# Will this change to a Trainium2 kernel pass its check?

The kernel runs 3 model parts in a row (fastc, vitl, phimoe) on the 8 cores of one Trainium2 chip. It is written with Tile and Bass and kept as a source tree under src/, which a build step joins into one file. The check builds it, runs it in the instruction-level simulator with the race detector on, and compares the outputs with a reference. The source before the change passes.

## The change

~~~diff
--- a/src/schedule.py
+++ b/src/schedule.py
@@ -67,7 +67,7 @@
     stream.start(15, behind=(v.mix_got,))
     own = Own(m, v)
     with opened(m, [h.last_got[:, :, :]], 1, "last") as cc:
-        project(m, v, h)
+        project(m, v, h, own)
         last_to_all(m, h, cc)
     with opened(m, [h.shares[:, :, :]], 1) as cc:
         last_mlp(m, v, h, own)
--- a/src/vitl/last.py
+++ b/src/vitl/last.py
@@ -6,7 +6,6 @@
     nc, pe, act, dve, rows = m.nc, m.pe, m.act, m.dve, slice(LAST, LAST + ROWS)
     with section(m, "vl_last") as done:
         own.begin(done)
-        own.up(12)
         ps = [m.arena.bank(6)[:, ROWS * j : ROWS * j + ROWS] for j in range(4)]
         for j in range(4):
             for k in range(8):
--- a/src/vitl/mlp.py
+++ b/src/vitl/mlp.py
@@ -13,12 +13,13 @@
     def use(self, tick, *tensors):
         for t in tensors:
             self.used[tick[0], id(t)] = tick, t
-    def up(self, n):
+    def up(self, n, hT={}):
         m, v, nc = self.m, self.v, self.m.nc
         for t in range(self.t, self.t + n):
             b, w = self.banks.take(), v.up[t // 8]
             ps = m.arena.bank(b)[:, 0:128]
             for i, k in enumerate(in_turn(8)):
+                m.pe.wait(hT.get(k))
                 last = nc.tensor.matmul(ps, lhsT=w[:, k, t % 8 * 128 : t % 8 * 128 + 128], rhs=v.hT[:, k, :], start=i == 0, stop=i == 7)
             ready = m.pe.did(last)
             m.act.wait(ready)
--- a/src/vitl/project.py
+++ b/src/vitl/project.py
@@ -29,7 +29,7 @@
             last = nc.tensor.matmul(ps, lhsT=v.mixT[:, k, :], rhs=v.wo[:, k, cols], start=False, stop=n == 7)
         v.norm.part(m, 0, c, ps, pe.did(last))
     return x
-def project(m, v, h):
+def project(m, v, h, own):
     nc, pe, act, dve, s = m.nc, m.pe, m.act, m.dve, v.norm
     with section(m, "vl_project") as done:
         turner = Turner(m, done, v.mixT, 128)
@@ -42,15 +42,19 @@
         done.at(pe.now(), s.xn[0])
         done.at(act.now(), s.xn[0], v.shift, *s.own(), m.arena.pairs[2])
         ticks = turner.scaled(v.hT, 8, lambda k: v.cols("g_m", k), lambda k: v.cols("b_m", k))
-        keep_warm(m, 5)
+        done.at(ticks[3], v.cols.cols)
+        done.at(ticks[7], v.cols.cols)
+        keep_warm(m, 2)
         dve.wait(ticks[3], ticks[7])
         sent = dve.did(nc.vector.tensor_copy(out=h.last_send[:, :, :], in_=v.hT[:, :, LAST : LAST + ROWS]))
         done.at(sent, h.last_send)
         for ps, cols in x:
             dve.did(nc.vector.tensor_tensor(v.xb[:, cols], ps, v.b_down[:, cols], ALU.add))
-        done.pe = [m.const.ident, m.const.pick, m.arena.pairs[0]]
-        done.act = [v.mixT, v.cols.cols]
-        done.dve = [v.mixT, v.cols.cols, v.xb, v.b_down, v.shift, *s.own(), *s.xn, *m.arena.pairs[1:3]]
+        own.begin(done)
+        own.up(12, dict(enumerate(ticks)))
+        own.end()
+        done.pe = [m.const.ident, m.const.pick]
+        done.dve = [v.xb, v.b_down, v.shift, *s.own(), *s.xn, *m.arena.pairs[1:3]]
         done.pool = [s.rstd, s.mv, m.const.half]
 def last_to_all(m, h, cc):
     cc.from_core(m, 7, h.last_got[:, :, :], h.last_send[:, :, :])
~~~

## Review

The diff moves own.up(12) from last.py into project and drops entries from the done lists there. This look reads src/vitl/project.py from its top: which banks, tensors and ticks does project hold at the point where own.begin and own.up now stand?

~~~text
$ cat -n src/vitl/project.py | sed -n '1,65p'
1	from src.common.consts import add_row
2	from src.common.engines import section
3	from src.common.names import ALU
4	from src.common.norms import Turner, in_turn
5	from src.common.warm import keep_warm
6	from src.phimoe.config import LAST, ROWS
7	from src.vitl.config import EPS, SLOPE
8	def turn_bias(m, v):
9	    nc, dve, b = m.nc, m.dve, v.cols.at["b_up"]
10	    with section(m, "vl_bias") as done:
11	        both = v.cols.cols[:, b : b + 32].unsqueeze(1).to_broadcast([128, 2, 32])
12	        dve.wait(dve.did(nc.vector.tensor_scalar(v.up2[:, :, :], both, SLOPE, None, ALU.mult)))
13	        pid, twice = m.pid_dve, v.up2[:, :, :].rearrange("p a t -> p (a t)")
14	        for t, u, n in ((0, pid, 4), (4, (pid & 6) + ((pid + 1) & 1), 4), (8, (pid & 6) + 2, 24)):
15	            dve.did(nc.vector.tensor_copy(out=v.b_up[:, t : t + n], in_=twice[:, m.ds(u * 4, n)]))
16	        done.dve = [v.cols.cols, v.up2, v.b_up]
17	def add_mix(m, v, turner):
18	    nc, pe = m.nc, m.pe
19	    x = [(m.arena.bank(b)[:, 0:n], slice(c, c + n)) for b, c, n in ((4, 0, 512), (5, 512, 256), (2, 768, 256))]
20	    for ps, cols in x:
21	        add_row(m, ps, v.b_o[:, cols], 0, 128)
22	        y0 = slice(cols.start % 512, (cols.stop - 1) % 512 + 1)
23	        nc.tensor.matmul(ps, lhsT=m.const.ident[:, :], rhs=v.xr[:, y0], start=False, stop=False)
24	    turner.flip(lambda k: v.mix_got[:, k, :], 8)
25	    mixT = turner.plain(v.mixT[:, :, :], 8)
26	    for c, (ps, cols) in enumerate(x):
27	        for n, k in enumerate(in_turn(8)):
28	            pe.wait(mixT[k])
29	            last = nc.tensor.matmul(ps, lhsT=v.mixT[:, k, :], rhs=v.wo[:, k, cols], start=False, stop=n == 7)
30	        v.norm.part(m, 0, c, ps, pe.did(last))
31	    return x
32	def project(m, v, h):
33	    nc, pe, act, dve, s = m.nc, m.pe, m.act, m.dve, v.norm
34	    with section(m, "vl_project") as done:
35	        turner = Turner(m, done, v.mixT, 128)
36	        x = add_mix(m, v, turner)
37	        done.at(pe.now(), v.mix_got, v.b_o, v.xr, v.mixT, v.wo, *m.arena.pairs[1:3])
38	        ready = s.by_both(m, x, EPS, v.shift)
39	        keep_warm(m, 9)
40	        turner.home = v.hT
41	        turner.flip(lambda k: s.xn[0][:, 128 * k : 128 * k + 128], 8, ready)
42	        done.at(pe.now(), s.xn[0])
43	        done.at(act.now(), s.xn[0], v.shift, *s.own(), m.arena.pairs[2])
44	        ticks = turner.scaled(v.hT, 8, lambda k: v.cols("g_m", k), lambda k: v.cols("b_m", k))
45	        keep_warm(m, 5)
46	        dve.wait(ticks[3], ticks[7])
47	        sent = dve.did(nc.vector.tensor_copy(out=h.last_send[:, :, :], in_=v.hT[:, :, LAST : LAST + ROWS]))
48	        done.at(sent, h.last_send)
49	        for ps, cols in x:
50	            dve.did(nc.vector.tensor_tensor(v.xb[:, cols], ps, v.b_down[:, cols], ALU.add))
51	        done.pe = [m.const.ident, m.const.pick, m.arena.pairs[0]]
52	        done.act = [v.mixT, v.cols.cols]
53	        done.dve = [v.mixT, v.cols.cols, v.xb, v.b_down, v.shift, *s.own(), *s.xn, *m.arena.pairs[1:3]]
54	        done.pool = [s.rstd, s.mv, m.const.half]
55	def last_to_all(m, h, cc):
56	    cc.from_core(m, 7, h.last_got[:, :, :], h.last_send[:, :, :])
~~~

Lines 19 and 49-50 show that project keeps its sums in banks 4, 5 and 2 until the vector adds, and the changed code places own.up(12) after them. This look reads src/vitl/mlp.py, named in the diff: which banks does own.up take, what waits before its first matmul into each, and what do begin and end record?

~~~text
$ cat -n src/vitl/mlp.py | sed -n '1,75p'
1	from src.common.engines import Banks, section
2	from src.common.names import ACT, ALU
3	from src.common.norms import in_turn
4	from src.vitl.config import PIECES, SLOPE
5	class Own:
6	    def __init__(self, m, v):
7	        self.m, self.v, self.t, self.piece, self.k = m, v, 0, 0, 0
8	    def begin(self, done):
9	        self.done, self.banks, self.made, self.used = done, Banks(self.m, (0, 1, 2, 3)), {}, {}
10	    def end(self):
11	        for tick, tensor in self.used.values():
12	            self.done.at(tick, tensor)
13	    def use(self, tick, *tensors):
14	        for t in tensors:
15	            self.used[tick[0], id(t)] = tick, t
16	    def up(self, n):
17	        m, v, nc = self.m, self.v, self.m.nc
18	        for t in range(self.t, self.t + n):
19	            b, w = self.banks.take(), v.up[t // 8]
20	            ps = m.arena.bank(b)[:, 0:128]
21	            for i, k in enumerate(in_turn(8)):
22	                last = nc.tensor.matmul(ps, lhsT=w[:, k, t % 8 * 128 : t % 8 * 128 + 128], rhs=v.hT[:, k, :], start=i == 0, stop=i == 7)
23	            ready = m.pe.did(last)
24	            m.act.wait(ready)
25	            self.made[t] = m.act.did(nc.scalar.activation(out=v.hid[t // 8][:, t % 8, :], in_=ps, func=ACT.Silu, scale=SLOPE, bias=v.b_up[:, t : t + 1]))
26	            self.banks.give(b, self.made[t])
27	            self.use(ready, w, v.hT, m.arena.pairs[b // 2])
28	            self.use(self.made[t], v.hid[t // 8], v.b_up, m.arena.pairs[b // 2])
29	        self.t += n
30	    def down(self, n):
31	        m, v, nc = self.m, self.v, self.m.nc
32	        for i in range(n):
33	            (first, width, b), k = PIECES[self.piece], self.k
34	            ps, pair = m.arena.bank(b)[:, 0:width], m.arena.pairs[b // 2]
35	            m.pe.wait(self.made.get(k), None if k else self.banks.free.get(b))
36	            last = nc.tensor.matmul(ps, lhsT=v.hid[k // 8][:, k % 8, :], rhs=v.down[k // 8][:, k % 8, first : first + width], start=k == 0, stop=k == 31)
37	            self.k = (k + 1) % 32
38	            if k % 8 == 7 or i == n - 1:
39	                ready = m.pe.did(last)
40	                self.use(ready, v.hid[k // 8], v.down[k // 8], pair)
41	            if k == 31:
42	                m.dve.wait(ready)
43	                y1 = v.y1[self.piece]
44	                made = m.dve.did(nc.vector.scalar_tensor_tensor(y1[:, :], ps, 1 / SLOPE, v.xb[:, first : first + width], ALU.mult, ALU.add))
45	                self.use(made, y1, v.xb, pair)
46	                self.piece += 1
47	def rest(m, v, own, n):
48	    with section(m, "vl_rest") as done:
49	        own.begin(done)
50	        own.down(n)
51	        own.end()
~~~

The diff removes own.up(12) from src/vitl/last.py, whose section begins own with its own done. This look reads that file from the top: which banks does last_mlp use, where does own continue, and what does it put in its done lists?

~~~text
$ cat -n src/vitl/last.py | sed -n '1,60p'
1	from src.common.engines import section
2	from src.common.names import ACT, ALU
3	from src.phimoe.config import LAST, ROWS
4	from src.vitl.config import SLOPE
5	def last_mlp(m, v, h, own):
6	    nc, pe, act, dve, rows = m.nc, m.pe, m.act, m.dve, slice(LAST, LAST + ROWS)
7	    with section(m, "vl_last") as done:
8	        own.begin(done)
9	        own.up(12)
10	        ps = [m.arena.bank(6)[:, ROWS * j : ROWS * j + ROWS] for j in range(4)]
11	        for j in range(4):
12	            for k in range(8):
13	                last = nc.tensor.matmul(ps[j], lhsT=v.up[0][:, k, 128 * j : 128 * j + 128], rhs=h.last_got[:, k, :], start=k == 0, stop=k == 7)
14	        act.wait(pe.did(last))
15	        for j in range(4):
16	            hid = act.did(nc.scalar.activation(out=h.last_hid[:, j, :], in_=ps[j], func=ACT.Silu, scale=SLOPE, bias=v.b_up[:, j : j + 1]))
17	        done.at(pe.now(), h.last_got, v.up[0])
18	        x = m.arena.bank(7)[:, 0:256]
19	        for k in range(8):
20	            last = nc.tensor.transpose(x[:, ROWS * k : ROWS * k + ROWS], v.xb[rows, k:1024:8], h.ident32[rows, rows])
21	        dve.wait(pe.did(last))
22	        kept = dve.did(nc.vector.tensor_scalar(h.last_x[:, :], x, h.flag[:, 0:1], None, ALU.mult))
23	        own.up(1)
24	        pe.wait(hid)
25	        share = m.arena.bank(6)[:, 128:384]
26	        for k in range(8):
27	            for j in range(4):
28	                last = nc.tensor.matmul(share[:, ROWS * k : ROWS * k + ROWS], lhsT=v.down[0][:, j, k:1024:8], rhs=h.last_hid[:, j, :], start=j == 0, stop=j == 3)
29	        dve.wait(pe.did(last), kept)
30	        made = dve.did(nc.vector.scalar_tensor_tensor(h.share[:, :], share, 1 / SLOPE, h.last_x[:, :], ALU.mult, ALU.add))
31	        done.at(pe.now(), v.xb, h.ident32, v.down[0], h.last_hid, m.arena.pairs[3])
32	        done.at(hid, h.last_hid, v.b_up, m.arena.pairs[3])
33	        done.at(made, h.last_x, h.flag, h.share, m.arena.pairs[3])
34	        own.up(15)
35	        own.end()
~~~

Line 9 of src/vitl/mlp.py gives own a fresh Banks over 0 to 3, while project's sum in bank 2 is read by the vector adds; last.py goes on with bank 6 and 7 beside own. This look reads src/common/engines.py, imported on line 1: what does a fresh Banks wait for, and what do section and done.at order?

~~~text
$ cat -n src/common/engines.py | sed -n '1,80p'
1	from contextlib import contextmanager
2	class Line:
3	    def __init__(self, sem, engine):
4	        self.engine, self.sem, self.n, self.seen = engine, sem, 0, {}
5	    def did(self, ins):
6	        ins.then_inc(self.sem, 1)
7	        self.n += 1
8	        return self, self.n
9	    def wait(self, *ticks):
10	        for tick in ticks:
11	            if tick is None:
12	                continue
13	            line, n = tick
14	            if self.seen.get(line, 0) < n:
15	                self.engine.wait_ge(line.sem, n)
16	                self.seen[line] = n
17	    def now(self):
18	        return self, self.n
19	class Done:
20	    def __init__(self):
21	        self.pe, self.act, self.dve, self.pool, self.more = [], [], [], [], {}
22	    def at(self, tick, *tensors):
23	        line, n = tick
24	        self.more.setdefault((line.sem, n), []).extend(tensors)
25	@contextmanager
26	def section(m, name):
27	    lines = {"pe": m.pe, "act": m.act, "dve": m.dve, "pool": m.pool}
28	    for line in lines.values():
29	        line.n, line.seen = 0, {}
30	    done, table = Done(), {}
31	    with m.tc.tile_critical(name=name, done=table):
32	        yield done
33	        for key, line in lines.items():
34	            tensors = getattr(done, key)
35	            assert line.n > 0 or not tensors, (name, key)
36	            if line.n:
37	                table.setdefault((line.sem, line.n), []).extend(whole(t) for t in tensors)
38	        for key, tensors in done.more.items():
39	            table.setdefault(key, []).extend(whole(t) for t in tensors)
40	def whole(t):
41	    return t[(slice(None),) * len(t.shape)]
42	class Banks:
43	    def __init__(self, m, banks):
44	        self.m, self.banks, self.turn, self.free = m, banks, 0, {}
45	    def take(self):
46	        b = self.banks[self.turn % len(self.banks)]
47	        self.turn += 1
48	        self.m.pe.wait(self.free.get(b))
49	        return b
50	    def give(self, b, tick):
51	        self.free[b] = tick
~~~

Lines 35 to 44 of project.py use Turner's flip and scaled, and by_both of v.norm, whose banks and writers were not shown there. This look greps for the places that define Turner, flip, scaled, plain, by_both and keep_warm: in which files and lines do the banks and ticks lie?

~~~text
$ grep -rnE 'class Turner|def (flip|scaled|plain|by_both|own|part|keep_warm|in_turn|add_row|section)\b|\.pairs\[|Banks\(' src
src/vitl/last.py:31:        done.at(pe.now(), v.xb, h.ident32, v.down[0], h.last_hid, m.arena.pairs[3])
src/vitl/last.py:32:        done.at(hid, h.last_hid, v.b_up, m.arena.pairs[3])
src/vitl/last.py:33:        done.at(made, h.last_x, h.flag, h.share, m.arena.pairs[3])
src/vitl/mlp.py:9:        self.done, self.banks, self.made, self.used = done, Banks(self.m, (0, 1, 2, 3)), {}, {}
src/vitl/mlp.py:27:            self.use(ready, w, v.hT, m.arena.pairs[b // 2])
src/vitl/mlp.py:28:            self.use(self.made[t], v.hid[t // 8], v.b_up, m.arena.pairs[b // 2])
src/vitl/mlp.py:34:            ps, pair = m.arena.bank(b)[:, 0:width], m.arena.pairs[b // 2]
src/vitl/project.py:37:        done.at(pe.now(), v.mix_got, v.b_o, v.xr, v.mixT, v.wo, *m.arena.pairs[1:3])
src/vitl/project.py:43:        done.at(act.now(), s.xn[0], v.shift, *s.own(), m.arena.pairs[2])
src/vitl/project.py:51:        done.pe = [m.const.ident, m.const.pick, m.arena.pairs[0]]
src/vitl/project.py:53:        done.dve = [v.mixT, v.cols.cols, v.xb, v.b_down, v.shift, *s.own(), *s.xn, *m.arena.pairs[1:3]]
src/vitl/fold.py:31:        done.act += [v.cols.cols, self.m.arena.pairs[0]]
src/vitl/fold.py:36:        done.pe = [v.raw, v.gb16, v.bv, m.const.pick, m.arena.pairs[1]]
src/vitl/fold.py:37:        done.dve = [v.bias, v.bv2, v.cols.cols, m.arena.pairs[1]]
src/vitl/enter.py:57:        done.act = [v.rinv, m.const.half, v.kT, v.V, v.bias, m.arena.pairs[1], m.arena.pairs[3]]
src/vitl/enter.py:58:        done.dve = [v.qT, v.V, v.bias, m.arena.pairs[0], m.arena.pairs[2]]
src/vitl/enter.py:63:        done.at(act.now(), v.kT, v.bias, m.arena.pairs[1], m.arena.pairs[2])
src/vitl/enter.py:64:        done.at(dve.now(), v.qT, v.bias, m.arena.pairs[0], m.arena.pairs[2])
src/vitl/enter.py:68:        done.act = [v.V, m.arena.pairs[3]]
src/vitl/enter.py:69:        done.dve = [v.V, m.arena.pairs[3]]
src/vitl/attend.py:28:        done.at(m.act.now(), v.qT, *v.PT, *m.arena.pairs[2:])
src/vitl/attend.py:33:            done.at(a.pair_free[p], m.arena.pairs[p])
src/vitl/attend.py:34:        done.dve = [m.const.tops, v.rinv, v.mix_send, m.arena.pairs[3]]
src/common/warm.py:8:def keep_warm(m, n, bank=0):
src/common/arena.py:23:        return self.pairs[i // 2][:, i % 2, :]
src/common/engines.py:26:def section(m, name):
src/common/consts.py:25:def add_row(m, out, rows, j, n, first=True, last=False):
src/common/attention.py:9:        self.ring, self.norm = Banks(m, (4, 5, 6)), None
src/common/attention.py:19:        ps = self.m.arena.pairs[p][:, :, :].rearrange("p b c -> p (b c)")
src/common/norms.py:13:    def part(self, m, g, c, x, ready):
src/common/norms.py:27:    def by_both(self, m, x, eps, shift):
src/common/norms.py:47:    def own(self):
src/common/norms.py:49:def in_turn(tiles, alone=False):
src/common/norms.py:52:class Turner:
src/common/norms.py:56:    def flip(self, src, tiles, xn=None, first=6):
src/common/norms.py:65:        self.done.at(ticks[1], m.arena.pairs[first // 2])
src/common/norms.py:71:        self.done.at(tick, self.m.arena.pairs[b // 2], self.home)
src/common/norms.py:72:    def plain(self, out, tiles, of=None):
src/common/norms.py:81:    def scaled(self, out, tiles, gain, bias, func=ACT.Identity, alone=False):
src/phimoe/leave.py:20:        done.pe = [h.y1T, h.own_rows, h.mixT, h.wo, m.arena.pairs[3]]
(70 lines in all)
~~~

Lines 43-48 of engines.py show that a fresh Banks has an empty free table, so first takes of banks 0-3 wait for nothing, bank 2 among them. The grep put Turner and by_both in src/common/norms.py. This look asks which banks they touch, and who covers v.mixT.

~~~text
$ cat -n src/common/norms.py | sed -n '1,80p'
1	from src.common.names import ACT, ALU, BF16, F32
2	class Norm:
3	    def __init__(self, m, name, rows, groups, width, first=0):
4	        self.rows, self.groups, self.width, self.p = rows, groups, width, slice(first, first + rows)
5	        self.parts = 1 if width <= 512 else 3
6	        at = m.arena.at
7	        self.stats = at(name + "_stats", [128, groups, self.parts, 6], F32)
8	        self.mv = at(name + "_mv", [128, groups, 2], F32)
9	        self.rstd = at(name + "_rstd", [128, groups], F32)
10	        self.xn = [at(f"{name}_xn{g}", [128, width], BF16) for g in range(groups)]
11	    def clear(self, m):
12	        return m.pool.did(m.nc.gpsimd.memset(self.mv[:, :, :], 1.0))
13	    def part(self, m, g, c, x, ready):
14	        m.dve.wait(ready)
15	        self.last = m.dve.did(m.nc.vector.bn_stats(out=self.stats[self.p, g, c, :], in_=x))
16	    def measure(self, m, g, eps):
17	        nc, dve, pool, p = m.nc, m.dve, m.pool, self.p
18	        dve.wait(self.last)
19	        dve.wait(dve.did(nc.vector.bn_aggr(out=self.mv[p, g, :], in_=self.stats[p, g, :, :])))
20	        pool.wait(dve.did(nc.vector.tensor_scalar(self.mv[p, g, 1:2], self.mv[p, g, 1:2], eps, None, ALU.add)))
21	        return pool.did(nc.gpsimd.tensor_tensor(self.rstd[:, g : g + 1], self.mv[:, g, 1:2], m.const.half[:, 0:1], ALU.pow))
22	    def rows_of(self, g):
23	        return self.mv[self.p, g, 0:1], self.rstd[self.p, g : g + 1]
24	    def apply(self, m, g, x, eps, root=None):
25	        m.dve.wait(root or self.measure(m, g, eps))
26	        return m.dve.did(m.nc.vector.tensor_scalar(self.xn[g][self.p, :], x, *self.rows_of(g), ALU.subtract, ALU.mult))
27	    def by_both(self, m, x, eps, shift):
28	        mean, root = self.rows_of(0)
29	        m.dve.wait(self.measure(m, 0, eps))
30	        m.act.wait(m.dve.did(m.nc.vector.scalar_tensor_tensor(shift[self.p, :], mean, -1.0, root, ALU.mult, ALU.mult)))
31	        for ps, cols in x[1:]:
32	            second = m.dve.did(m.nc.vector.tensor_scalar(self.xn[0][self.p, cols], ps, mean, root, ALU.subtract, ALU.mult))
33	        ps, cols = x[0]
34	        first = m.act.did(m.nc.scalar.activation(out=self.xn[0][self.p, cols], in_=ps, func=ACT.Identity, scale=root, bias=shift[self.p, :]))
35	        return first, second
36	    def norm(self, m, g, x, eps, ready):
37	        self.part(m, g, 0, x, ready)
38	        return self.apply(m, g, x, eps)
39	    def norm_both(self, m, made, eps):
40	        x0, t = made[0]()
41	        self.part(m, 0, 0, x0, t)
42	        root = self.measure(m, 0, eps)
43	        x1, t1 = made[1]()
44	        first = self.apply(m, 0, x0, eps, root)
45	        self.part(m, 1, 0, x1, t1)
46	        return [first, self.apply(m, 1, x1, eps)]
47	    def own(self):
48	        return [self.stats, self.mv, self.rstd]
49	def in_turn(tiles, alone=False):
50	    half = tiles // 2
51	    return list(range(tiles)) if alone else [k for j in range(half) for k in (half + j, j)]
52	class Turner:
53	    def __init__(self, m, done, home, rows, p=None):
54	        self.m, self.done, self.home, self.rows, self.p, self.free = m, done, home, rows, p or slice(0, 128), {}
55	        self.pitch = self.p.stop - self.p.start
56	    def flip(self, src, tiles, xn=None, first=6):
57	        m, half, ticks = self.m, tiles // 2, []
58	        for i in range(2):
59	            m.pe.wait(*(xn if xn and isinstance(xn[0], tuple) else (xn,)), self.free.get(first + i))
60	            for j in range(half):
61	                to = m.arena.bank16(first + i)[:, j * self.pitch : (j + 1) * self.pitch]
62	                t = m.nc.tensor.transpose(to, src(i * half + j), m.const.ident[self.p, self.p])
63	            ticks.append(m.pe.did(t))
64	        self.flipped = first, ticks
65	        self.done.at(ticks[1], m.arena.pairs[first // 2])
66	        return self.flipped
67	    def _bank(self, b, half):
68	        return self.m.arena.bank16(b)[:, 0 : half * self.pitch].rearrange("p (k t) -> p k t", t=self.pitch)
69	    def _read(self, b, tick):
70	        self.free[b] = tick
71	        self.done.at(tick, self.m.arena.pairs[b // 2], self.home)
72	    def plain(self, out, tiles, of=None):
73	        m, half, ticks, (first, flipped) = self.m, tiles // 2, [], of or self.flipped
74	        for i, line in enumerate((m.act, m.dve)):
75	            line.wait(flipped[i])
76	            src, dst = self._bank(first + i, half)[:, :, 0 : self.rows], out[:, i * half : (i + 1) * half, :]
77	            t = line.did(m.nc.scalar.copy(out=dst, in_=src) if i == 0 else m.nc.vector.tensor_copy(out=dst, in_=src))
78	            self._read(first + i, t)
79	            ticks += [t] * half
80	        return ticks
~~~

The grep listed no order of sections, and the moved own.up(12) reads v.b_up, which turn_bias writes on line 15 of project.py. This look reads src/schedule.py around the hunk: does turn_bias stand before project?

~~~text
$ cat -n src/schedule.py | sed -n '30,90p'
30	        cc.send(*to_heads(f))
31	    with opened(m, [f.V[:, :, 0:64]], 3, "values") as cc:
32	        values(m, f)
33	        cc.send(*values_to_heads(f))
34	    other_diagonals(m, f)
35	    stream.start(3, 4, 5, 6, behind=(f.kT, f.V))
36	    with opened(m, [f.mix_got[0:84, :, :]], 1) as cc:
37	        fc_attend.attend(m, f)
38	        cc.send(fc_attend.to_owners(f))
39	    stream.start(8, 9, behind=(f.mix_got,))
40	    load_small(m, f, v, h)
41	    with opened(m, [c[:, :, :, :] for c in v.c_all], 2) as cc:
42	        conv(m, f)
43	        stream.start(10, 11)
44	        ffn(m, f, f.x, "f2", f.f2up, f.f2down, Fold(m, v), then_out(m, f), 5)
45	        turn_out(m, f, 0)
46	        cc.send(to_next(f, v, 0))
47	        second_group(m, f)
48	        fold_bias_now(m, v)
49	        turn_keys(m, h, (0, 1))
50	        turn_out(m, f, 1)
51	        cc.send(to_next(f, v, 1))
52	def vitl(m, f, v, h, stream, y0_all):
53	    turn_bias(m, v)
54	    enter(m, v)
55	    stream.start(12, behind=v.c_all)
56	    plan, outs = rows_plan(f, v, y0_all)
57	    with opened(m, outs, 2, "aside") as cc:
58	        cc.point_to_point(m, plan, outs)
59	    stream.start(7, 13, 14)
60	    v.load_late(m, h)
61	    with opened(m, [v.mix_got[:, :, :]], 1) as cc:
62	        vl_attend.attend(m, v)
63	        cc.send(vl_attend.to_owners(v))
64	    store_rows(m, f, y0_all)
65	    prepare(m, h)
66	    turn_keys(m, h, (2, 3))
67	    stream.start(15, behind=(v.mix_got,))
68	    own = Own(m, v)
69	    with opened(m, [h.last_got[:, :, :]], 1, "last") as cc:
70	        project(m, v, h)
71	        last_to_all(m, h, cc)
72	    with opened(m, [h.shares[:, :, :]], 1) as cc:
73	        last_mlp(m, v, h, own)
74	        cc.send(shares_to_all(h))
75	    stream.start(16, 17, 18, behind=(h.shares,))
76	    return own
77	def phimoe(m, v, h, own):
78	    store = m.nc.sync.dma_start
79	    rows = m.outs[1][:, :].rearrange("(r p) f -> p r f", p=128)
80	    def y1_out(i):
81	        cols = slice(PIECES[i][0], PIECES[i][0] + PIECES[i][1])
82	        store(out=rows[:, 0, cols], in_=v.y1[i][:, :])
83	        store(out=rows[:, 1:8, cols], in_=h.y1_all[i][:, 1:8, :])
84	    y1 = [(h.y1_all[i][:, :, :], v.y1[i][:, :]) for i in range(len(PIECES))]
85	    with opened(m, [out for out, _ in y1[:2]], 2, "aside") as cc:
86	        ph_attend.attend(m, h, own)
87	        cc.gather(m, *y1[:2])
88	    with opened(m, [h.mix_all[:, :, :]], 1) as cc:
89	        cc.send(mix_to_all(h))
90	    with opened(m, [*(out for out, _ in y1[2:]), h.y2_all[:, :]], len(PIECES) - 1, "aside") as cc:
~~~

Lines 21-28 of mlp.py show own.up reading v.up, v.hT and v.b_up and writing v.hid, and no printed line yet shows where these are placed. This look greps for these names and v.mixT, v.wo and v.xb over src/vitl: who allocates them?

~~~text
$ grep -rnE '\b(hid|hT|b_up|mixT|xb|b_down|last_send)\b.*=|self\.(up|wo|down|hid|hT|b_up|mixT|xb|b_down)\b' src/vitl
src/vitl/last.py:16:            hid = act.did(nc.scalar.activation(out=h.last_hid[:, j, :], in_=ps[j], func=ACT.Silu, scale=SLOPE, bias=v.b_up[:, j : j + 1]))
src/vitl/mlp.py:22:                last = nc.tensor.matmul(ps, lhsT=w[:, k, t % 8 * 128 : t % 8 * 128 + 128], rhs=v.hT[:, k, :], start=i == 0, stop=i == 7)
src/vitl/mlp.py:25:            self.made[t] = m.act.did(nc.scalar.activation(out=v.hid[t // 8][:, t % 8, :], in_=ps, func=ACT.Silu, scale=SLOPE, bias=v.b_up[:, t : t + 1]))
src/vitl/mlp.py:36:            last = nc.tensor.matmul(ps, lhsT=v.hid[k // 8][:, k % 8, :], rhs=v.down[k // 8][:, k % 8, first : first + width], start=k == 0, stop=k == 31)
src/vitl/project.py:15:            dve.did(nc.vector.tensor_copy(out=v.b_up[:, t : t + n], in_=twice[:, m.ds(u * 4, n)]))
src/vitl/project.py:25:    mixT = turner.plain(v.mixT[:, :, :], 8)
src/vitl/project.py:29:            last = nc.tensor.matmul(ps, lhsT=v.mixT[:, k, :], rhs=v.wo[:, k, cols], start=False, stop=n == 7)
src/vitl/project.py:47:        sent = dve.did(nc.vector.tensor_copy(out=h.last_send[:, :, :], in_=v.hT[:, :, LAST : LAST + ROWS]))
src/vitl/state.py:27:        self.mixT = at("vl_mixT", [128, 8, 128], BF16)
src/vitl/state.py:30:        self.b_down = at("vl_b_down", [128, 1024], BF16)
src/vitl/state.py:31:        self.xb = at("vl_xb", [128, 1024], F32)
src/vitl/state.py:34:        self.hT = at("vl_hT", [128, 8, 128], BF16)
src/vitl/state.py:35:        self.hid = [at(f"vl_hid{j}", [128, 8, 128], BF16) for j in range(4)]
src/vitl/state.py:41:        self.wo = stream.add("vl_wo", 7, 0, i["vitl_w_o"])
src/vitl/state.py:43:        self.up = [stream.place(f"vl_up{j}", 8 + j, 0, 8, 1024) for j in range(4)]
src/vitl/state.py:44:        self.down = [stream.place(f"vl_down{j}", 12 + j, 0, 8, 1024) for j in range(3)] + [at("vl_down3", [128, 8, 1024], BF16)]
src/vitl/state.py:47:            stream.load(f"vl_up{j}", 8 + j, self.up[j], [(self.up[j][:, :, 128 * t : 128 * (t + n)], up[:, :, m.ds(u * 512, 128 * n)]) for t, u, n in parts])
src/vitl/state.py:48:            stream.load(f"vl_down{j}", 12 + j, self.down[j], [(self.down[j][:, t : t + n, :], down[:, m.ds(u * 4, n), :]) for t, u, n in parts])
src/vitl/state.py:50:        self.b_up = at("vl_b_up", [128, 32], F32)
src/vitl/state.py:61:            batch.load(q, self.b_down, (self.b_down[:, :], i["vitl_b_down"].unsqueeze(0).to_broadcast([128, 1024])))
~~~

Lines 53 and 70 of schedule.py set turn_bias before project, and line 39 starts streams 8 and 9, the numbers of up[0] and up[1] at state.py line 43; in norms.py, lines 72-80 (plain) give act the first half and dve the second. This look greps where the arena puts vl_hid, vl_hT and neighbours: do live bytes meet?

~~~text
$ grep -rnE 'vl_hid|vl_hT|vl_mixT|vl_xb|vl_b_up|vl_xn|vl_shift|vl_norm|vl_b_down|last_send|vl_mix_got|vl_xr|vl_b_o|def at|def place' src
src/vitl/project.py:47:        sent = dve.did(nc.vector.tensor_copy(out=h.last_send[:, :, :], in_=v.hT[:, :, LAST : LAST + ROWS]))
src/vitl/project.py:48:        done.at(sent, h.last_send)
src/vitl/project.py:56:    cc.from_core(m, 7, h.last_got[:, :, :], h.last_send[:, :, :])
src/vitl/state.py:26:        self.mix_got = at("vl_mix_got", [128, 8, 128], BF16)
src/vitl/state.py:27:        self.mixT = at("vl_mixT", [128, 8, 128], BF16)
src/vitl/state.py:28:        self.xr = at("vl_xr", [128, 512], BF16)
src/vitl/state.py:29:        self.b_o = at("vl_b_o", [128, 1024], BF16)
src/vitl/state.py:30:        self.b_down = at("vl_b_down", [128, 1024], BF16)
src/vitl/state.py:31:        self.xb = at("vl_xb", [128, 1024], F32)
src/vitl/state.py:33:        self.shift = at("vl_shift", [128, 1], F32)
src/vitl/state.py:34:        self.hT = at("vl_hT", [128, 8, 128], BF16)
src/vitl/state.py:35:        self.hid = [at(f"vl_hid{j}", [128, 8, 128], BF16) for j in range(4)]
src/vitl/state.py:50:        self.b_up = at("vl_b_up", [128, 32], F32)
src/vitl/attend.py:24:def attend(m, v):
src/common/arena.py:10:    def at(self, name, shape, dtype):
src/common/engines.py:22:    def at(self, tick, *tensors):
src/common/stream.py:24:    def place(self, name, slot, inner, k, n):
src/common/memory.py:69:    "vl_b_o": (25600, "ffn2", "project"),
src/common/memory.py:84:    "vl_b_up": (12544, "enter", "pattend"),
src/common/memory.py:88:    "vl_mix_got": (20480, "vattend", "mlp"),
src/common/memory.py:89:    "vl_xr": (24576, "enter", "project"),
src/common/memory.py:90:    "vl_b_down": (35840, "vattend", "project"),
src/common/memory.py:100:    "vl_mixT": (22528, "project", "project"),
src/common/memory.py:101:    "vl_xb": (31744, "project", "leave"),
src/common/memory.py:105:    "vl_shift": (27712, "project", "project"),
src/common/memory.py:107:    "vl_hT": (40096, "project", "pattend"),
src/common/memory.py:108:    "ph_last_send": (59392, "project", "mlp"),
src/common/memory.py:111:    "vl_hid0": (2048, "mlp", "leave"),
src/common/memory.py:112:    "vl_hid1": (4096, "mlp", "leave"),
src/common/memory.py:113:    "vl_hid2": (6144, "mlp", "leave"),
src/common/memory.py:114:    "vl_hid3": (8192, "mlp", "leave"),
src/phimoe/state.py:20:        self.last_send = at("ph_last_send", [128, 8, ROWS], BF16)
src/phimoe/attend.py:59:def attend(m, h, own):
src/build.py:181:    def place(name):
src/fastc/attend.py:27:def attend(m, f):
~~~

Lines 56-61 of norms.py put flips in banks 6 and 7, away from own's banks 0-3, and line 32 has dve read x[1:], which includes bank 2. Lines 81 on were not shown. This look reads them: which engine and tick stand behind ticks[3] and ticks[7], and what does scaled record?

~~~text
$ cat -n src/common/norms.py | sed -n '81,100p'
81	    def scaled(self, out, tiles, gain, bias, func=ACT.Identity, alone=False):
82	        m, half, ticks, (first, flipped) = self.m, tiles // 2, [], self.flipped
83	        for i in range(2):
84	            by_act = i == 0 or alone or func != ACT.Identity
85	            line = m.act if by_act else m.dve
86	            line.wait(flipped[i])
87	            for j in range(half):
88	                k, src = i * half + j, self._bank(first + i, half)[:, j, 0 : self.rows]
89	                if by_act:
90	                    t = m.nc.scalar.activation(out=out[:, k, :], in_=src, func=func, scale=gain(k), bias=bias(k))
91	                else:
92	                    t = m.nc.vector.tensor_scalar(out[:, k, :], src, gain(k), bias(k), ALU.mult, ALU.add)
93	                ticks.append(line.did(t))
94	            self._read(first + i, ticks[-1])
95	        return ticks
~~~

Lines 84-94 of norms.py give ticks[3] to act and ticks[7] to dve; memory.py lines 111-112 place vl_hid0 at 2048 and vl_hid1 at 4096, with life from mlp, while the change writes them in project. This look reads memory.py: which tile with life through project lies in bytes 2048 to 6143?

~~~text
$ cat -n src/common/memory.py | sed -n '58,122p'
58	    "fc_bc_b_out": (7168, "conv", "out"),
59	    "fc_gate": (32768, "conv", "conv"),
60	    "fc_u": (35456, "conv", "conv"),
61	    "vl_c_all0": (51200, "conv", "enter"),
62	    "vl_c_all1": (56320, "conv", "enter"),
63	    "vl_rows": (208896, "conv", "ffn2"),
64	    "vl_bv": (209984, "conv", "out"),
65	    "vl_gb16": (209408, "conv", "out"),
66	    "ph_rows": (210496, "conv", "keys"),
67	    "ph_flag": (209440, "conv", "mlp"),
68	    "vl_V": (13952, "ffn2", "vattend"),
69	    "vl_b_o": (25600, "ffn2", "project"),
70	    "fc_y00": (40960, "ffn2", "vattend"),
71	    "vl_qT": (43008, "ffn2", "vattend"),
72	    "vl_kT": (47104, "ffn2", "vattend"),
73	    "vl_cols": (209152, "ffn2", "project"),
74	    "vl_gain": (209920, "ffn2", "ffn2"),
75	    "vl_bv2": (210240, "ffn2", "enter"),
76	    "fc_cT0": (16064, "out", "enter"),
77	    "fc_cT1": (16704, "out", "enter"),
78	    "fc_y01": (41984, "out", "vattend"),
79	    "vl_bias": (209952, "out", "enter"),
80	    "vl_c": (2048, "enter", "enter"),
81	    "vl_rinv": (209536, "enter", "vattend"),
82	    "vl_up2": (12288, "enter", "enter"),
83	    "ph_gb_rows": (27648, "enter", "keys"),
84	    "vl_b_up": (12544, "enter", "pattend"),
85	    "vl_PT0": (2048, "vattend", "vattend"),
86	    "vl_PT1": (6144, "vattend", "vattend"),
87	    "vl_mix_send": (18432, "vattend", "project"),
88	    "vl_mix_got": (20480, "vattend", "mlp"),
89	    "vl_xr": (24576, "enter", "project"),
90	    "vl_b_down": (35840, "vattend", "project"),
91	    "ph_cols": (210752, "keys", "pattend"),
92	    "ph_gb": (210784, "keys", "pattend"),
93	    "ph_own_rows": (211904, "keys", "leave"),
94	    "ident32": (210944, "keys", "pattend"),
95	    "ph_mask": (211456, "keys", "pattend"),
96	    "ph_tiles16": (211520, "keys", "keys"),
97	    "ph_rot": (211648, "keys", "pattend"),
98	    "ph_avg": (14912, "keys", "pattend"),
99	    "ph_ones": (15168, "keys", "pattend"),
100	    "vl_mixT": (22528, "project", "project"),
101	    "vl_xb": (31744, "project", "leave"),
102	    "vl_n_stats": (37888, "project", "project"),
103	    "vl_n_mv": (27648, "project", "project"),
104	    "vl_n_rstd": (27680, "project", "project"),
105	    "vl_shift": (27712, "project", "project"),
106	    "vl_n_xn0": (38016, "project", "project"),
107	    "vl_hT": (40096, "project", "pattend"),
108	    "ph_last_send": (59392, "project", "mlp"),
109	    "vl_down3": (43008, "keys", "leave"),
110	    "ph_last_got": (28672, "project", "mlp"),
111	    "vl_hid0": (2048, "mlp", "leave"),
112	    "vl_hid1": (4096, "mlp", "leave"),
113	    "vl_hid2": (6144, "mlp", "leave"),
114	    "vl_hid3": (8192, "mlp", "leave"),
115	    "ph_last_x": (59904, "mlp", "mlp"),
116	    "ph_last_hid": (60928, "mlp", "mlp"),
117	    "ph_share": (12800, "mlp", "pattend"),
118	    "ph_shares": (22528, "mlp", "pattend"),
119	    "ph_y1T": (29184, "pattend", "leave"),
120	    "vl_y10": (10240, "pattend", "leave"),
121	    "ph_xT": (15680, "pattend", "pattend"),
122	    "ph_c": (15936, "pattend", "pattend"),
~~~

The grep pointed to at on line 10 and bank on line 23 of src/common/arena.py, which decide the placement and what bank(2) is. This look reads that file: how do bank numbers map onto pairs, and is a bank one address for project and own alike?

~~~text
$ cat -n src/common/arena.py | sed -n '1,40p'
1	from src.common.memory import FIXED_AT, PLAN, RING_AT, SLAB, SLOT, verify
2	from src.common.names import BF16, F32
3	BANK = 512
4	class Arena:
5	    def __init__(self, nc):
6	        self.nc, self.sizes = nc, {}
7	        self.base = (nc.sbuf_base + 31) // 32 * 32
8	        self.slab = nc.alloc_sbuf_tensor("slab", [128, SLAB // 4], F32)
9	        self.pairs = [nc.alloc_psum_tensor(f"banks{2 * i}{2 * i + 1}", [128, 2, BANK], F32) for i in range(4)]
10	    def at(self, name, shape, dtype):
11	        size = 4 if dtype == F32 else 2
12	        for n in shape[1:]:
13	            size *= n
14	        self.sizes[name] = size
15	        return self.nc.alloc_sbuf_tensor_at(name, shape, dtype, offset=self.base + PLAN[name][0])
16	    def on(self, name, shape, dtype, offset):
17	        assert RING_AT <= offset < FIXED_AT + SLOT
18	        return self.nc.alloc_sbuf_tensor_at(name, shape, dtype, offset=self.base + offset)
19	    def check(self):
20	        assert self.sizes.keys() == PLAN.keys(), self.sizes.keys() ^ PLAN.keys()
21	        verify(self.sizes)
22	    def bank(self, i):
23	        return self.pairs[i // 2][:, i % 2, :]
24	    def bank16(self, i):
25	        return self.bank(i).bitcast(BF16)
~~~

Lines 85-101 and 111-112 of memory.py show no tile with life into project in bytes 2048 to 6143; arena.py line 23 shows bank 2 is the same PSUM region for project and own. The hazard left to test is bank 2: does the run report the vector add's read against own.up's matmul as unordered?

## Verdict

1. The change runs own.up(12) inside vl_project; before, it ran in vl_last, behind the section boundary.
2. Bank 2 likely fires. project.py line 19 holds columns 768-1023 in bank(2)[:, 0:256]. The last of the vector adds (lines 49-50) reads it after ticks[7] on dve. Own.begin (mlp.py line 9) makes a fresh Banks over 0-3; engines.py line 44 gives it an empty free table, so take at line 48 waits for nothing. Tile t=2 therefore starts a matmul into bank(2)[:, 0:128]. Of the hT ticks that PE waits for in own.up, those for k 0-3 are act counts and those for k 4-7 are dve counts earlier than the add (norms.py lines 83-95). The add's own ticks are waited on by no PE line, so read and overwrite are unordered. arena.py line 23 makes both the same bank.
3. Banks 4 and 5 are outside own's banks; the flips use 6 and 7 (norms.py line 56).
4. hT reads are guarded by the new waits for each k. b_up is written in vl_bias, ahead of project (schedule.py lines 53, 70).
5. vl_hid0 and vl_hid1 occupy 2048-6143; vl_PT0 and vl_c there end before project (memory.py lines 80, 85).
6. Open: how Tile treats the shortened done lists, v.mixT and v.cols.cols; likely covered by norms.py line 71 and the new done.at lines. It weighs less than step 2.

Forecast: data race.

## The check

~~~text
tile_stack_fastc_vitl_phimoe.py: 39 modules, 2020 lines
E   concourse.bass_interp.WorkerRaceCondition: Worker process crashed during simulation: 1 (exit code 1), 2 (exit code 1), 3 (exit code 1), 4 (exit code 1), 5 (exit code 1), 6 (exit code 1), 7 (exit code 1), 8 (exit code 1)
E   Worker 1 raised bass_rust.PsumBankConflict: PSUM bank conflict (core 0): DVE READ(banks23) and the earlier PE WRITE(banks23) both use PSUM bank 2, partitions 0-31, and nothing orders them: the earlier instruction is PE instruction #1332 and engine DVE is only synchronized with PE instructions through #1306. Two engines may not access one 2048-byte PSUM bank within the same 32-partition quadrant at the same time, reads included and whether or not their bytes overlap (here partitions 0-127 on PE and 0-127 on DVE): the bank is one single-ported RAM per partition and the hardware does not arbitrate. On trn2 the NEFF runs to completion and NRT reports TRAINIUM_NC_ERROR_TYPE_PSUM_COLLISION (NRT_EXEC_COMPLETED_WITH_ERR, code 1004), a colliding read can return corrupted data and a colliding Activation or DVE write is mostly dropped; measured for every pairing of a PE write, an Activation read or write and a DVE read or write in one block, clean across quadrants and across banks. Order the two with a semaphore wait, or put them on different banks. (neuron-cc's scheduler fences such pairs,
E   Prior Instruction I-3834 :  PE Matmult out=[dt.float32@banks23_set:[[1024, 128], [1, 128]]] in=[dt.bfloat16@timed_kernel/vl_hT_197_set+384:[[1024, 128], [1, 128]], dt.bfloat16@timed_kernel/vl_up0_211_set+3328:[[8192, 128], [1, 128]]] start_tensor_calc=False stop_tensor_calc=True tile_size=(128, 128) tile_position=(0, 0)  update:S[did_pe]++1 layer=timed_kernel
E   Current Instruction I-3798 : DVE TensorTensor out=[dt.float32@timed_kernel/vl_xb_191_set+768:[[1024, 128], [1, 256]]] in=[dt.float32@banks23_set:[[1024, 128], [1, 256]], dt.bfloat16@timed_kernel/vl_b_down_190_set+768:[[1024, 128], [1, 256]]] op=AluOpType.add  update:S[did_dve]++1 layer=timed_kernel
E   Prior WRITE AP: PhysicalAccessPattern(ap=[[1024, 128], [1, 128]], offset=0, dtype=dt.float32, dynamic_ap_info=None, memref='banks23', memsetref='banks23_set', shape_register=None, bass_ap=None)
E   Current READ AP: PhysicalAccessPattern(ap=[[1024, 128], [1, 256]], offset=0, dtype=dt.float32, dynamic_ap_info=None, memref='banks23', memsetref='banks23_set', shape_register=None, bass_ap=None)
E   Prior Instruction Traceback:
E     File "test_sim_stack_fastc_vitl_phimoe.py", line 1161, in test_tile_stack_fastc_vitl_phimoe
E       _rtest()
E     File "test_sim_stack_fastc_vitl_phimoe.py", line 867, in test_tile_stack_fastc_vitl_phimoe
E       _ret = tile_stack_fastc_vitl_phimoe_kernel(tc, ins, outs)
E     File "src/main.py:12, in tile_stack_fastc_vitl_phimoe_kernel
E       schedule__run(common_machine__Machine(tc, ins, outs))
E     File "src/schedule.py:109, in schedule__run
E       schedule__phimoe(m, v, h, schedule__vitl(m, f, v, h, stream, y0_all))
E     File "src/schedule.py:70, in schedule__vitl
E       vitl_project__project(m, v, h, own)
E     File "src/vitl/project.py:54, in vitl_project__project
E       own.up(12, dict(enumerate(ticks)))
E     File "src/vitl/mlp.py:23, in up
E       last = nc.tensor.matmul(ps, lhsT=w[:, k, t % 8 * 128 : t % 8 * 128 + 128], rhs=v.hT[:, k, :], start=i == 0, stop=i == 7)
E   Current Instruction Traceback:
E     File "test_sim_stack_fastc_vitl_phimoe.py", line 1161, in test_tile_stack_fastc_vitl_phimoe
E       _rtest()
E     File "test_sim_stack_fastc_vitl_phimoe.py", line 867, in test_tile_stack_fastc_vitl_phimoe
E       _ret = tile_stack_fastc_vitl_phimoe_kernel(tc, ins, outs)
E     File "src/main.py:12, in tile_stack_fastc_vitl_phimoe_kernel
E       schedule__run(common_machine__Machine(tc, ins, outs))
E     File "src/schedule.py:109, in schedule__run
E       schedule__phimoe(m, v, h, schedule__vitl(m, f, v, h, stream, y0_all))
E     File "src/schedule.py:70, in schedule__vitl
E       vitl_project__project(m, v, h, own)
E     File "src/vitl/project.py:52, in vitl_project__project
E       dve.did(nc.vector.tensor_tensor(v.xb[:, cols], ps, v.b_down[:, cols], common_names__ALU.add))
E   (The other workers' errors are in this exception's `raised`, and on stderr.)
1 failed
~~~

## Finding the cause

The run reported the PSUM bank 2 conflict between DVE's add into vl_xb and PE's own.up matmul, as weighed in step 2. This patch hands the add's tick to own's Banks for bank 2: does the check then pass, and does the open matter of the shortened done lists show any fault?

The message is PsumBankConflict on core 0: the DVE TensorTensor that writes vl_xb at column 768 reads banks23, and a PE matmul of own.up (mlp.py line 23) writes the same PSUM bank 2 with no order between them. DVE is synchronized with PE through #1306, while the matmul is #1332. project.py line 19 keeps columns 768-1023 in bank 2 until the last vector add. The change calls own.begin and own.up(12) in this same section, where Own.begin makes a fresh Banks over 0-3 with an empty free table, so the first take of bank 2 waits for no tick. PE waits for the hT ticks, whose last dve count comes before the adds. Formerly own.up(12) stood in vl_last, a later section. The line that set it off is own.up(12, dict(enumerate(ticks))).

~~~diff
--- a/src/vitl/project.py
+++ b/src/vitl/project.py
@@ -49,8 +49,9 @@
         sent = dve.did(nc.vector.tensor_copy(out=h.last_send[:, :, :], in_=v.hT[:, :, LAST : LAST + ROWS]))
         done.at(sent, h.last_send)
         for ps, cols in x:
-            dve.did(nc.vector.tensor_tensor(v.xb[:, cols], ps, v.b_down[:, cols], ALU.add))
+            added = dve.did(nc.vector.tensor_tensor(v.xb[:, cols], ps, v.b_down[:, cols], ALU.add))
         own.begin(done)
+        own.banks.give(2, added)
         own.up(12, dict(enumerate(ticks)))
         own.end()
         done.pe = [m.const.ident, m.const.pick]
~~~

The check likely passes: PE waits for the last add, which reads bank 2, before the first matmul of own.up into bank 2, while the matmuls into banks 0 and 1 still start on the hT ticks. A fault from the shortened done lists remains possible but unlikely.

~~~text
tile_stack_fastc_vitl_phimoe.py: 39 modules, 2021 lines
Relative error of output 0 in the simulator: 3.701e-03
Relative error of output 1 in the simulator: 4.550e-03
Relative error of output 2 in the simulator: 5.669e-03
1 passed
~~~

The fix was run again with one part left out at a time (lines of the changed kernel):
- src/vitl/project.py:52: needed; without it: E   NameError: name 'added' is not defined
- src/vitl/project.py:54: needed; without it: E   concourse.bass_interp.WorkerRaceCondition: Worker process crashed during simulation: 1 (exit code 1), 2 (exit code 1), 3 (exit code 1), 4 (exit code 1), 5 (exit code 1), 6 (exit code 1), 7 (exit c

## Why

In src/vitl/project.py the last vector add reads columns 768-1023 from PSUM bank 2 into vl_xb. The change issues own.up(12) after that add in the same section. Own.begin makes a fresh Banks with an empty free table, so PE waits for no tick of that add before tile t=2, the first in bank 2; the dve counts among the hT ticks are earlier. The run reported PsumBankConflict between the add and that tile's last matmul. With own.banks.give(2, added) the check passed; with that line left out, WorkerRaceCondition returned, in a message cut before it names tiles.

In these runs a matmul of own.up into bank 2 conflicted with project's last add when both stood in one section without a wait for the add's tick; the check passed with that wait, and with own.up(12) in the later section vl_last.

Read before the verdict: src/vitl/project.py:1-65, src/vitl/mlp.py:1-75, src/vitl/last.py:1-60, src/common/engines.py:1-80, src/common/norms.py:1-80, src/schedule.py:30-90, src/common/norms.py:81-100, src/common/memory.py:58-122, src/common/arena.py:1-40.
